# Will this change to a Trainium2 kernel pass its check?

The kernel runs 3 model parts in a row (glmedge, zamba, falcon3) on the 8 cores of one Trainium2 chip. It is written with Tile and Bass and kept as a source tree under src/, which a build step joins into one file. The check builds it, runs it in the instruction-level simulator with the race detector on, and compares the outputs with a reference. The source before the change passes.

## The change

~~~diff
--- a/src/common/arena.py
+++ b/src/common/arena.py
@@ -21,8 +21,11 @@
         return self.tensors[name]
 class Bank:
     def __init__(self, k, name, handle):
-        self.k, self.name = k, name
+        self.k, self.name, self.handle = k, name, handle
         self.f32, self.bf = handle[:], handle[:].bitcast(BF)
+    def resume(self):
+        self.k.now.used.setdefault(self.name, self.handle[:])
+        return self
     def free(self, *marks):
         self.k.last(self.name, *marks)
         self.k.held.discard(self.name)
--- a/src/common/ctx.py
+++ b/src/common/ctx.py
@@ -8,7 +8,7 @@
         engines = (nc.tensor, nc.scalar, nc.vector, nc.gpsimd)
         self.lanes = [Lane(tc, eng, name) for eng, name in zip(engines, ("pe", "act", "dve", "pool"))]
         self.pe, self.act, self.dve, self.pool = self.lanes
-        self.sp, self.now, self.held, self.qkv = nc.sync, None, set(), {}
+        self.sp, self.now, self.held, self.qkv, self.acc = nc.sync, None, set(), {}, None
         self.arena = Arena(nc, stack)
         self.stream = Stream(self)
         self.mm = Ring(self, self.arena.banks[0:4])
--- a/src/common/lanes.py
+++ b/src/common/lanes.py
@@ -31,7 +31,10 @@
             span = self.spans.setdefault(name, {})
             span.update((i, lane.count) for i, lane in enumerate(self.k.lanes) if lane.count > before[i])
     def ends_of(self, name):
-        return self.ends.get(name) or [(self.k.lanes[i], count) for i, count in self.spans[name].items()]
+        if name in self.ends:
+            return self.ends[name]
+        span = self.spans.get(name) or {i: lane.count for i, lane in enumerate(self.k.lanes) if lane.count}
+        return [(self.k.lanes[i], count) for i, count in span.items()]
 @contextmanager
 def section(k, name):
     for lane in k.lanes:
--- /dev/null
+++ b/src/common/warm.py
@@ -0,0 +1,7 @@
+def warm(k, n):
+    bank, taps = k.mm.hold(k.pe), k.t("cbias")
+    wide = taps[:].unsqueeze(1).broadcast_to([128, 4, 128])
+    for _ in range(n):
+        mm = k.pe.matmul(bank.f32.rearrange("p (a b) -> p a b", a=4), lhsT=k.t("ident")[:], rhs=wide, start=True, stop=True)
+    bank.free(k.pe.tick(mm))
+
--- a/src/glmedge/ffn.py
+++ b/src/glmedge/ffn.py
@@ -4,17 +4,18 @@
 def stats(k, b):
     r = k.t(f"r2{b}")[:, 0:1]
     k.now.post(f"r2{b}", norms.gathered(k, r, k.t(f"x1g{b}")[:, :, 256:258], c.D, c.EPS))
-def half(k, b, n):
-    t, now, r = k.t, k.now, k.t(f"r2{b}")[:, 0:1]
-    sil, part = t(f"sil{n}"), t(f"hid{b % 2}")[:, 384 * n : 384 * n + 384]
-    gate, full = product(k, b, f"wg{n}")
+def gate(k, b, n):
+    now, bank, full = k.now, *product(k, b, f"wg{n}")
     k.act.wait(full, *now.get(f"r2{b}"), *now.get(f"sil{n} read"))
-    ready = k.act.tick(k.act.activation(sil[:], gate.f32[:, 0:384], ACTF.Silu, scale=r))
-    gate.free(ready)
-    up, full = product(k, b, f"wu{n}")
-    k.dve.wait(full, ready, *now.get(f"hid{b % 2}{n} read"))
-    ready = k.dve.tick(k.dve.scalar_tensor_tensor(part, up.f32[:, 0:384], r, sil[:], ALU.mult, ALU.mult))
-    up.free(ready)
+    ready = k.act.tick(k.act.activation(k.t(f"sil{n}")[:], bank.f32[:, 0:384], ACTF.Silu, scale=k.t(f"r2{b}")[:, 0:1]))
+    bank.free(ready)
+    now.post(f"sil{n}", ready)
+def up(k, b, n):
+    now, bank, full = k.now, *product(k, b, f"wu{n}")
+    part = k.t(f"hid{b % 2}")[:, 384 * n : 384 * n + 384]
+    k.dve.wait(full, *now.get(f"sil{n}"), *now.get(f"r2{b}"), *now.get(f"hid{b % 2}{n} read"))
+    ready = k.dve.tick(k.dve.scalar_tensor_tensor(part, bank.f32[:, 0:384], k.t(f"r2{b}")[:, 0:1], k.t(f"sil{n}")[:], ALU.mult, ALU.mult))
+    bank.free(ready)
     now.post(f"sil{n} read", ready)
     now.post(f"hid{b % 2}{n}", ready)
     k.last(f"x1g{b}", full, *now.get(f"r2{b}"))
--- a/src/glmedge/qkv.py
+++ b/src/glmedge/qkv.py
@@ -9,10 +9,9 @@
         mm = k.pe.matmul(k.qkv[b].f32, lhsT=hT[:, 8 * h + ch, :], rhs=w[:, ch, :], start=h == ch == 0, stop=h == 1 and ch == 7)
     full = k.pe.tick(mm)
     k.last(f"wqkv{h}", full)
-    if h:
-        split(k, b, k.qkv[b], full)
-def split(k, b, bank, full):
-    t = k.t
+    k.now.post(f"qkv{b}", full)
+def split(k, b):
+    t, bank, full = k.t, k.qkv[b], k.now.get(f"qkv{b}")[0]
     r = t(f"r1{b}")[:, 0:1]
     heads, qkb = bank.f32[:, 0:384].rearrange("p (h e) -> p h e", h=3), t(f"qkb{b % 2}")
     k.act.wait(full, *k.now.get(f"r1{b}"), *k.now.get("rot0 read"))
--- a/src/schedule.py
+++ b/src/schedule.py
@@ -50,69 +50,74 @@
             do(enter.stats, b)
             do(qkv.products, b, 0)
         do(qkv.products, 0, 1)
+        do(qkv.split, 0)
         do(qkv.products, 1, 1)
         do(qkv.columns, 0)
         do(attend.scores, 0)
+        do(qkv.split, 1)
         do(attend.weigh, 0)
         do(qkv.products, 2, 1)
+        do(attend.turn, 0)
         do(qkv.columns, 1)
-        do(attend.turn, 0)
+        do(attend.mix, 0)
         do(attend.scores, 1)
-        do(attend.mix, 0)
+        do(qkv.split, 2)
         do(attend.weigh, 1)
         do(qkv.columns, 2)
+        do(attend.turn, 1)
         do(attend.scores, 2)
-        do(attend.turn, 1)
+        do(attend.mix, 1)
         do(attend.weigh, 2)
-        do(attend.mix, 1)
         do(attend.turn, 2)
         do(attend.mix, 2)
     for b in BLOCKS:
         x.gather(t(f"mixg{b}")[:].rearrange("p r h t -> p r (h t)"), t(f"mixs{b}")[:].rearrange("p h t -> p (h t)"))
     for b in BLOCKS:
         with section(k, f"project{b}") as do:
-            if b == 0:
-                do(project.product, 0)
-            if b < 2:
-                do(project.product, b + 1)
+            do(project.product, b)
             do(project.pack, b)
         x.gather(t(f"x1g{b}")[:], t(f"pay{b}")[:])
     issue("loads3", [k.stream.hold("x1g0"), *load.ffn(k, 1), *load.down(k), *load2.constants(k), *load2.first(k), *load2.gate(k)])
     issue("loads4", [*load3.keys(k, 0), *load3.keys(k, 1)])
     with section(k, "ffn01") as do:
         do(ffn.stats, 0)
-        do(ffn.half, 0, 0)
+        do(ffn.gate, 0, 0)
+        do(ffn.up, 0, 0)
         do(ffn.stats, 1)
-        do(ffn.half, 1, 0)
+        do(ffn.gate, 1, 0)
+        do(ffn.up, 1, 0)
         do(ffn.turn, 0, 0)
-        do(ffn.half, 0, 1)
+        do(ffn.gate, 0, 1)
+        do(ffn.up, 0, 1)
         do(ffn.turn, 1, 0)
-        do(ffn.half, 1, 1)
+        do(ffn.gate, 1, 1)
         do(ffn.turn, 0, 1)
+        do(ffn.up, 1, 1)
         do(down.product, 0)
         do(ffn.turn, 1, 1)
         do(ffn.stats, 2)
-        do(ffn.half, 2, 0)
+        do(ffn.gate, 2, 0)
+        do(ffn.up, 2, 0)
         do(down.product, 1)
         do(ffn.turn, 2, 0)
     for b in (0, 1):
         x.scatter(t(f"recv{b}")[:, :, 0:256], t(f"part{b % 2}")[:, :, 0:256])
     with section(k, "ffn2") as do:
         do(down.leave, 0)
-        do(ffn.half, 2, 1)
+        do(ffn.gate, 2, 1)
         do(down.pack, 0)
+        do(ffn.up, 2, 1)
+    x.gather(t("x1g0")[:], t("pay0")[:])
+    with section(k, "down2") as do:
         do(ffn.turn, 2, 1)
         do(down.product, 2)
         do(down.leave, 1)
         do(down.pack, 1)
-    x.gather(t("x1g0")[:], t("pay0")[:])
     x.scatter(t("recv2")[:, :, 0:256], t("part0")[:, :, 0:256])
     x.gather(t("x1g1")[:], t("pay1")[:])
-    for b in (0, 1):
-        x.rows(0, b, t(f"res2{b}")[:])
     setup.start(k)
     setup3.constants(k)
-    issue("loads5", [*load2.out(k), *load3.constants(k), *load3.products(k), *load3.out(k)])
+    issue("loads5", [k.stream.hold("x1g1"), *load2.out(k), *load3.constants(k), *load3.products(k), *load3.out(k)])
 def layer2(k):
     t, x, issue = k.t, k.exchange, k.stream.issue
     with section(k, "first") as do:
@@ -159,34 +164,36 @@
         do(scan.links, 1, 0)
         do(taps.weigh, 2)
         do(gate.leave, 0)
+        do(inproj.gate, 2)
         do(hand.hand)
     x.gather(t("h3g")[:], t("pay3")[:])
-    x.rows(1, 0, t("res30")[:])
+    for b in (0, 1):
+        x.rows(0, b, t(f"res2{b}")[:])
     with section(k, "products3") as do:
-        do(inproj.gate, 2)
         do(steps.sums, 2)
         do(taps.shift, 2)
-        do(keys.keys, 0)
-        do(qkv3.products)
-    x.gather(t("q3g")[:], t("q3s")[:])
-    issue("loads6", [*load3.keys(k, 2), *load3.values(k)])
-    setup3.zeros(k)
-    with section(k, "ssm1") as do:
         do(scan.mix, 1, 0)
         do(scan.fades, 1, 1)
         do(scan.links, 1, 1)
+        do(qkv3.products)
+    x.gather(t("q3g")[:], t("q3s")[:])
+    x.rows(1, 0, t("res30")[:])
+    issue("loads6", load3.values(k))
+    setup3.zeros(k)
+    with section(k, "ssm1") as do:
+        do(scan.mix, 1, 1)
+        do(gate.combine, 1)
         do(taps.columns, 2)
         do(steps.rows, 2)
+        do(keys.keys, 0)
         do(keys.keys, 1)
-        do(scan.mix, 1, 1)
-        do(gate.combine, 1)
         do(scan.fades, 2, 0)
         do(scan.links, 2, 0)
         do(gate.turn, 1)
         do(steps.values, 2)
         do(gate.out, 1)
     x.scatter(t("recv1")[:], t("part1")[:])
-    issue("loads7", load3.keys(k, 3))
+    issue("loads7", [*load3.keys(k, 2), *load3.keys(k, 3)])
     for b in BLOCKS:
         x.store(0, b)
     with section(k, "scan2") as do:
--- a/src/zamba/gate.py
+++ b/src/zamba/gate.py
@@ -4,8 +4,8 @@
 def combine(k, b):
     t, now, m = k.t, k.now, k.t("m")[:]
     k.dve.wait(*now.get("acc"), *now.get("vskip"), *now.get("m read"))
-    summed = k.dve.tick(k.dve.tensor_tensor(m, now.acc.f32, t("vskip")[:], ALU.add))
-    now.acc.free(summed)
+    summed = k.dve.tick(k.dve.tensor_tensor(m, k.acc.resume().f32, t("vskip")[:], ALU.add))
+    k.acc.free(summed)
     now.post("vskip read", summed)
     k.dve.wait(summed, *now.get(f"sz{b % 2}"))
     gated = k.dve.tick(k.dve.tensor_tensor(m, m, t(f"sz{b % 2}")[:], ALU.mult))
--- a/src/zamba/scan.py
+++ b/src/zamba/scan.py
@@ -36,11 +36,10 @@
 def mix(k, b, r):
     t, now, i = k.t, k.now, ring(b, r)
     mask = t(f"mask{i}")
-    if r == 0:
-        now.acc = k.mm.hold(k.pe)
+    k.acc = k.mm.hold(k.pe) if r == 0 else k.acc.resume()
     k.pe.wait(*now.get(f"mask{i}"), *now.get(f"vdt{r}"))
     for h in range(8):
-        out = now.acc.f32[:, h * 64 : (h + 1) * 64]
+        out = k.acc.f32[:, h * 64 : (h + 1) * 64]
         mm = k.pe.matmul(out, lhsT=mask[:, h, :], rhs=t("vdt")[:, r, h, :], start=r == h == 0, stop=r == b and h == 7)
     full = k.pe.tick(mm)
     now.post(f"mask{i} read", full)
~~~

## Review

The change moves sections and adds Bank.resume, k.acc and a new src/common/warm.py. Which waits and tile lifetimes does src/common/lanes.py build, and how does a section collect the tiles it used?

~~~text
$ cat -n src/common/lanes.py | sed -n '1,80p'
1	from contextlib import contextmanager
2	class Lane:
3	    def __init__(self, tc, eng, name):
4	        self.eng, self.sem = eng, tc.alloc_semaphore(name)
5	        self.start()
6	    def __getattr__(self, name):
7	        return getattr(self.eng, name)
8	    def start(self):
9	        self.count, self.seen = 0, {}
10	    def tick(self, inst):
11	        inst.then_inc(self.sem, 1)
12	        self.count += 1
13	        return self, self.count
14	    def wait(self, *marks):
15	        for lane, count in filter(None, marks):
16	            if self.seen.get(id(lane), 0) < count:
17	                self.eng.wait_ge(lane.sem, count)
18	                self.seen[id(lane)] = count
19	class Section:
20	    def __init__(self, k):
21	        self.k, self.used, self.ends, self.spans, self.marks = k, {}, {}, {}, {}
22	        self.stage = set()
23	    def post(self, name, *marks):
24	        self.marks[name] = marks
25	    def get(self, name):
26	        return self.marks.get(name, ())
27	    def do(self, stage, *args):
28	        before, self.stage = [lane.count for lane in self.k.lanes], set()
29	        stage(self.k, *args)
30	        for name in self.stage:
31	            span = self.spans.setdefault(name, {})
32	            span.update((i, lane.count) for i, lane in enumerate(self.k.lanes) if lane.count > before[i])
33	    def ends_of(self, name):
34	        return self.ends.get(name) or [(self.k.lanes[i], count) for i, count in self.spans[name].items()]
35	@contextmanager
36	def section(k, name):
37	    for lane in k.lanes:
38	        lane.start()
39	    done, k.now = {}, Section(k)
40	    with k.tc.tile_critical(name=name, done=done):
41	        yield k.now.do
42	        for lane in k.lanes:
43	            if lane.count:
44	                done[lane.sem, lane.count] = []
45	        for tensor, whole in k.now.used.items():
46	            for lane, count in k.now.ends_of(tensor):
47	                done.setdefault((lane.sem, count), []).append(whole)
48	    k.now = None
~~~

src/common/lanes.py lines 19-48 show marks are per section, get returns an empty tuple for an absent mark (lines 25-26), and tile ends come from last or from stage spans (lines 33-47). How do Bank, the ring of banks and tile placement work in src/common/arena.py?

~~~text
$ cat -n src/common/arena.py | sed -n '1,80p'
1	from concourse import mybir
2	from src.common.types import BF, F32, P
3	KB = 1024
4	BASE, SIZE = 16512, 212_800
5	class Arena:
6	    def __init__(self, nc, stack):
7	        self.nc, self.tensors, self.spans = nc, {}, {}
8	        left = nc._sbuf_addr_for_side("left")
9	        stack.enter_context(nc.sbuf_tensor("arena", [P, BASE - left + SIZE], mybir.dt.uint8))
10	        self.banks = [nc.alloc_psum_tensor(f"bank{i}", [P, 512], F32) for i in range(8)]
11	    def place(self, name, offset, shape, dtype=BF):
12	        size = 4 if dtype == F32 else 2
13	        for n in shape[1:]:
14	            size *= n
15	        assert offset % 32 == 0 and offset + size <= SIZE, (name, offset, size)
16	        assert name not in self.tensors, name
17	        self.spans[name] = (offset, offset + size)
18	        self.tensors[name] = self.nc.alloc_sbuf_tensor_at(name, list(shape), dtype, offset=BASE + offset)
19	        return self.tensors[name]
20	    def __getitem__(self, name):
21	        return self.tensors[name]
22	class Bank:
23	    def __init__(self, k, name, handle):
24	        self.k, self.name = k, name
25	        self.f32, self.bf = handle[:], handle[:].bitcast(BF)
26	    def free(self, *marks):
27	        self.k.last(self.name, *marks)
28	        self.k.held.discard(self.name)
29	class Ring:
30	    def __init__(self, k, banks):
31	        self.k, self.banks, self.turn = k, banks, 0
32	    def hold(self, lane):
33	        handle = self.banks[self.turn % len(self.banks)]
34	        self.turn += 1
35	        name = handle.name
36	        assert name not in self.k.held, f"{name} is still in use"
37	        self.k.held.add(name)
38	        self.k.now.used[name] = handle[:]
39	        lane.wait(*self.k.now.ends.get(name, ()))
40	        return Bank(self.k, name, handle)
~~~

How does src/common/ctx.py define t, last, the held set and the rings that hold banks?

~~~text
$ cat -n src/common/ctx.py | sed -n '1,70p'
1	from src.common.arena import Arena, Ring
2	from src.common.lanes import Lane
3	from src.common.stream import Stream
4	class Ctx:
5	    def __init__(self, tc, ins, outs, stack):
6	        nc = tc.nc
7	        self.tc, self.nc, self.ins, self.outs, self.stack = tc, nc, ins, outs, stack
8	        engines = (nc.tensor, nc.scalar, nc.vector, nc.gpsimd)
9	        self.lanes = [Lane(tc, eng, name) for eng, name in zip(engines, ("pe", "act", "dve", "pool"))]
10	        self.pe, self.act, self.dve, self.pool = self.lanes
11	        self.sp, self.now, self.held, self.qkv = nc.sync, None, set(), {}
12	        self.arena = Arena(nc, stack)
13	        self.stream = Stream(self)
14	        self.mm = Ring(self, self.arena.banks[0:4])
15	        self.tr = Ring(self, self.arena.banks[4:6])
16	        self.sm = Ring(self, self.arena.banks[6:8])
17	    def t(self, name):
18	        if self.now:
19	            self.now.used[name] = self.arena[name][:]
20	            self.now.stage.add(name)
21	        return self.arena[name]
22	    def last(self, name, *marks):
23	        self.now.ends[name] = marks
~~~

What is the order of sections, stages, collectives and loads in src/schedule.py lines 1-80 before the change?

~~~text
$ cat -n src/schedule.py | sed -n '1,80p'
1	from src.common import consts
2	from src.common import plan as m
3	from src.common.exchange import Exchange
4	from src.common.lanes import section
5	from src.common.types import BF
6	from src.falcon3 import attend as attend3
7	from src.falcon3 import hand, keys
8	from src.falcon3 import load as load3
9	from src.falcon3 import out as out3
10	from src.falcon3 import plan as plan3
11	from src.falcon3 import qkv as qkv3
12	from src.falcon3 import setup as setup3
13	from src.glmedge import attend, down, enter, ffn, load, project, qkv
14	from src.glmedge import plan as plan1
15	from src.zamba import gate, inproj, scan, setup, steps, taps
16	from src.zamba import load as load2
17	from src.zamba import plan as plan2
18	BLOCKS = range(3)
19	def run(k):
20	    place(k)
21	    with k.tc.manual_schedule():
22	        start(k)
23	        layer1(k)
24	        layer2(k)
25	def place(k):
26	    consts.place(k, m.CONST)
27	    plan1.place(k.arena)
28	    plan2.place(k.arena)
29	    plan3.place(k.arena)
30	    k.y = [[k.nc.dram_tensor(f"y{layer}_{b}", [128, 8, 256], BF)[:] for b in BLOCKS] for layer in range(2)]
31	def start(k):
32	    t = k.t
33	    k.sp_id, k.pool_id, k.dve_id = k.sp.partition_id(), k.pool.partition_id(), k.dve.partition_id()
34	    issue = k.stream.issue
35	    issue("constants", load.constants(k), k.act)
36	    issue("loads1", [*load.block(k, 0), *load.attention(k, 0), *load.block(k, 1), *load.block(k, 2), *load.attention(k, 1)])
37	    issue("loads2", [*load.out(k), *load.residual(k), *load.ffn(k, 0)])
38	    consts.build(k)
39	    qkv.double(k)
40	    for b in BLOCKS:
41	        k.pool.memset(t(f"pay{b}")[:], 0.0)
42	    buffers = [t(f"{name}{b}")[:] for name in ("mixg", "x1g", "recv") for b in BLOCKS] + [t(n)[:] for n in ("h3g", "q3g", "m3g", "y3g")]
43	    k.exchange = Exchange(k, buffers + k.y[0] + k.y[1], 25)
44	def layer1(k):
45	    t, x, issue = k.t, k.exchange, k.stream.issue
46	    with section(k, "attention") as do:
47	        do(consts.columns, 26)
48	        for b in BLOCKS:
49	            do(enter.columns, b)
50	            do(enter.stats, b)
51	            do(qkv.products, b, 0)
52	        do(qkv.products, 0, 1)
53	        do(qkv.products, 1, 1)
54	        do(qkv.columns, 0)
55	        do(attend.scores, 0)
56	        do(attend.weigh, 0)
57	        do(qkv.products, 2, 1)
58	        do(qkv.columns, 1)
59	        do(attend.turn, 0)
60	        do(attend.scores, 1)
61	        do(attend.mix, 0)
62	        do(attend.weigh, 1)
63	        do(qkv.columns, 2)
64	        do(attend.scores, 2)
65	        do(attend.turn, 1)
66	        do(attend.weigh, 2)
67	        do(attend.mix, 1)
68	        do(attend.turn, 2)
69	        do(attend.mix, 2)
70	    for b in BLOCKS:
71	        x.gather(t(f"mixg{b}")[:].rearrange("p r h t -> p r (h t)"), t(f"mixs{b}")[:].rearrange("p h t -> p (h t)"))
72	    for b in BLOCKS:
73	        with section(k, f"project{b}") as do:
74	            if b == 0:
75	                do(project.product, 0)
76	            if b < 2:
77	                do(project.product, b + 1)
78	            do(project.pack, b)
79	        x.gather(t(f"x1g{b}")[:], t(f"pay{b}")[:])
80	    issue("loads3", [k.stream.hold("x1g0"), *load.ffn(k, 1), *load.down(k), *load2.constants(k), *load2.first(k), *load2.gate(k)])
~~~

The changed schedule shows that mix 1,0 leaves its bank held across two sections. src/common/arena.py line 36 refuses a second hold of a held bank, and free overwrites ends at line 27. The hazards are a ring collision and stale bank ends. How do fades, links and mix in src/zamba/scan.py order masks, and how is ring computed?

~~~text
$ cat -n src/zamba/scan.py | sed -n '1,60p'
1	from src.common.types import ACTF, ALU, P
2	def ring(b, r):
3	    return (b * (b + 1) // 2 + r) % 2
4	def fades(k, b, r):
5	    t, now, runT, i = k.t, k.now, k.t("runT"), ring(b, r)
6	    fade = t(f"fade{i}")
7	    k.pe.wait(*now.get(f"runT{b}"))
8	    for q in range(2):
9	        bank = k.sm.hold(k.pe)
10	        heads = bank.f32.rearrange("p (h t) -> p h t", h=4)
11	        for h in range(4):
12	            pick = lambda name: t(name)[:, 4 * q + h : 4 * q + h + 1].broadcast_to([72, P])
13	            k.pe.matmul(heads[:, h, :], lhsT=pick("sel"), rhs=runT[:, b, :], start=h == 0, stop=False)
14	            mm = k.pe.matmul(heads[:, h, :], lhsT=runT[:, r, :], rhs=pick("nsel"), start=False, stop=r < b and h == 3)
15	        if r == b:
16	            later = t("fbias")[:].unsqueeze(1).broadcast_to([P, 4, P])
17	            mm = k.pe.matmul(heads, lhsT=t("ident")[:], rhs=later, start=False, stop=True)
18	        full = k.pe.tick(mm)
19	        k.act.wait(full, *now.get(f"fade{i} read"))
20	        ready = k.act.tick(k.act.activation(fade[:, 4 * q : 4 * q + 4, :], heads, ACTF.Exp))
21	        bank.free(ready)
22	    now.post(f"fade{i}", ready)
23	def links(k, b, r):
24	    t, now, i, bank = k.t, k.now, ring(b, r), k.tr.hold(k.pe)
25	    k.pe.wait(*now.get(f"pgT{b}"))
26	    full = k.pe.tick(k.pe.matmul(bank.f32[:, 0:P], lhsT=t("pgT")[:, 0, r, :], rhs=t("pgT")[:, 1, b, :], start=True, stop=True))
27	    k.act.wait(full, *now.get("link read"))
28	    ready = k.act.tick(k.act.copy(t("link")[:], bank.f32[:, 0:P]))
29	    bank.free(ready)
30	    k.dve.wait(ready, *now.get(f"fade{i}"), *now.get(f"mask{i} read"))
31	    both = t("link")[:].unsqueeze(1).broadcast_to([P, 8, P])
32	    ready = k.dve.tick(k.dve.tensor_tensor(t(f"mask{i}")[:], t(f"fade{i}")[:], both, ALU.mult))
33	    now.post("link read", ready)
34	    now.post(f"fade{i} read", ready)
35	    now.post(f"mask{i}", ready)
36	def mix(k, b, r):
37	    t, now, i = k.t, k.now, ring(b, r)
38	    mask = t(f"mask{i}")
39	    if r == 0:
40	        now.acc = k.mm.hold(k.pe)
41	    k.pe.wait(*now.get(f"mask{i}"), *now.get(f"vdt{r}"))
42	    for h in range(8):
43	        out = now.acc.f32[:, h * 64 : (h + 1) * 64]
44	        mm = k.pe.matmul(out, lhsT=mask[:, h, :], rhs=t("vdt")[:, r, h, :], start=r == h == 0, stop=r == b and h == 7)
45	    full = k.pe.tick(mm)
46	    now.post(f"mask{i} read", full)
47	    now.post("acc", full)
~~~

links and mix in src/zamba/scan.py lines 23-47 order mask0 and mask1. How does split in src/glmedge/qkv.py release its bank, and what marks does it set?

~~~text
$ cat -n src/glmedge/qkv.py | sed -n '1,60p'
1	from src.common.types import ACTF, ALU, P
2	from src.glmedge import config as c
3	def products(k, b, h):
4	    hT, w = k.t(f"hT{b}"), k.t(f"wqkv{h}")
5	    if h == 0:
6	        k.qkv[b] = k.mm.hold(k.pe)
7	    k.pe.wait(*k.now.get(f"hT{b} half{h}"))
8	    for ch in range(8):
9	        mm = k.pe.matmul(k.qkv[b].f32, lhsT=hT[:, 8 * h + ch, :], rhs=w[:, ch, :], start=h == ch == 0, stop=h == 1 and ch == 7)
10	    full = k.pe.tick(mm)
11	    k.last(f"wqkv{h}", full)
12	    if h:
13	        split(k, b, k.qkv[b], full)
14	def split(k, b, bank, full):
15	    t = k.t
16	    r = t(f"r1{b}")[:, 0:1]
17	    heads, qkb = bank.f32[:, 0:384].rearrange("p (h e) -> p h e", h=3), t(f"qkb{b % 2}")
18	    k.act.wait(full, *k.now.get(f"r1{b}"), *k.now.get("rot0 read"))
19	    near = k.act.tick(k.act.activation(t("rot0")[:], heads[:, :, 0:64], ACTF.Copy, scale=r))
20	    k.act.wait(*k.now.get(f"qkb{b % 2} read"))
21	    far = k.act.tick(k.act.activation(qkb[:, :, 64:128], heads[:, :, 64:128], ACTF.Copy, scale=r))
22	    v = k.act.tick(k.act.activation(t("v1")[:, b, :], bank.f32[:, 384:512], ACTF.Copy, scale=r))
23	    bank.free(v)
24	    k.now.post(f"v1{b}", v)
25	    k.dve.wait(near, *k.now.get(f"qkb{b % 2} read"))
26	    k.now.post(f"qkb{b % 2}", far, turn(k, qkb[:, :, 0:64], t("cos2")[:, b, :], t("sin1")[:, b, :]))
27	def turn(k, out, cos, sin):
28	    src, rot1, rot2 = k.t("rot0")[:], k.t("rot1")[:], k.t("rot2")[:]
29	    pairs = lambda a: a.rearrange("p h (i two) -> p h i two", two=2)
30	    wide = lambda a: a.unsqueeze(1).broadcast_to([P, 3, 32])
31	    tt = k.dve.tensor_tensor
32	    k.dve.wait(*k.now.get("rot read"))
33	    tt(rot1, src, cos.unsqueeze(1).broadcast_to([P, 3, 64]), ALU.mult)
34	    tt(rot2[:, :, :, 0], pairs(src)[:, :, :, 1], wide(sin), ALU.mult)
35	    read = k.dve.tick(tt(rot2[:, :, :, 1], pairs(src)[:, :, :, 0], wide(sin), ALU.mult))
36	    k.now.post("rot0 read", read)
37	    k.dve.wait(read)
38	    tt(pairs(out)[:, :, :, 0], pairs(rot1)[:, :, :, 0], rot2[:, :, :, 0], ALU.subtract)
39	    done = k.dve.tick(tt(pairs(out)[:, :, :, 1], pairs(rot1)[:, :, :, 1], rot2[:, :, :, 1], ALU.add))
40	    k.now.post("rot read", done)
41	    return done
42	def columns(k, b):
43	    bank, qkb = k.tr.hold(k.pe), k.t(f"qkb{b % 2}")
44	    k.pe.wait(*k.now.get(f"qkb{b % 2}"))
45	    for h in range(3):
46	        flip = k.pe.transpose(bank.bf[:, h * P : (h + 1) * P], qkb[:, h, :], k.t("ident")[:])
47	    full = k.pe.tick(flip)
48	    k.now.post(f"qkb{b % 2} read", full)
49	    k.act.wait(full)
50	    ready = k.act.tick(k.act.copy(k.t("qkT")[:, :, b, :], bank.bf[:, 0:384].rearrange("p (h t) -> p h t", h=3)))
51	    bank.free(ready)
52	    k.now.post(f"qkT{b}", ready)
53	def double(k):
54	    for i in range(2):
55	        k.pool.tensor_copy(k.t("cos2")[:].rearrange("p b (i two) -> p b i two", two=2)[:, :, :, i], k.t("cos1")[:])
~~~

Which banks and waits do scores, weigh, turn and mix use in src/glmedge/attend.py?

~~~text
$ cat -n src/glmedge/attend.py | sed -n '1,75p'
1	from src.common.types import ACTF, ALU, P, X
2	from src.glmedge import config as c
3	def scores(k, b):
4	    t, now, qkT, i = k.t, k.now, k.t("qkT"), b % 2
5	    n, prob, probn = (b + 1) * P, k.t(f"prob{i}"), k.t(f"probn{i}")
6	    top, neg, tot, inv = (t(f"soft{i}")[:, o : o + 2] for o in (0, 2, 4, 6))
7	    banks = [k.mm.hold(k.pe), k.mm.hold(k.pe)] if b == 2 else [k.sm.hold(k.pe)] * 2
8	    parts = [bank.f32[:, 0:n] if b == 2 else bank.f32[:, h * n : (h + 1) * n] for h, bank in enumerate(banks)]
9	    k.pe.wait(*now.get(f"qkT{b}"))
10	    for h, s in enumerate(parts):
11	        k.pe.matmul(s, lhsT=qkT[:, h, b, :], rhs=qkT[:, 2, 0 : b + 1, :], start=True, stop=False)
12	        full = k.pe.tick(k.pe.matmul(s[:, b * P : n], lhsT=t("ident")[:], rhs=t("cbias")[:], start=False, stop=True))
13	    k.dve.wait(full, *now.get(f"softmax{i} over"))
14	    for h, s in enumerate(parts):
15	        high = k.dve.tick(k.dve.reduce_max(top[:, h : h + 1], s, X))
16	    k.dve.wait(high)
17	    negated = k.dve.tick(k.dve.tensor_scalar(neg, top, -c.SCALE, None, ALU.mult))
18	    k.act.wait(negated, *now.get(f"softmax{i} over"))
19	    for h, s in enumerate(parts):
20	        exp = k.act.tick(k.act.activation(prob[:, h, 0:n], s, ACTF.Exp, bias=neg[:, h : h + 1], scale=c.SCALE, accum_out=tot[:, h : h + 1]))
21	    for bank in {bank.name: bank for bank in banks}.values():
22	        bank.free(exp)
23	    now.post(f"exp{b}", exp)
24	def weigh(k, b):
25	    now, i, n = k.now, b % 2, (b + 1) * P
26	    tot, inv = (k.t(f"soft{i}")[:, o : o + 2] for o in (4, 6))
27	    k.dve.wait(*now.get(f"exp{b}"))
28	    over = k.dve.tick(k.dve.reciprocal(inv, tot))
29	    k.dve.wait(over, *now.get(f"probn{i} read"))
30	    for h in range(2):
31	        scaled = k.dve.tick(k.dve.tensor_scalar(k.t(f"probn{i}")[:, h, 0:n], k.t(f"prob{i}")[:, h, 0:n], inv[:, h : h + 1], None, ALU.mult))
32	    now.post(f"softmax{i} over", scaled)
33	    now.post(f"probn{i}", scaled)
34	def turn(k, b):
35	    bank, i = k.tr.hold(k.pe), b % 2
36	    probn, flip = k.t(f"probn{i}"), bank.bf[:, 0 : 6 * P].rearrange("p (h r t) -> p h r t", h=2, r=3)
37	    k.pe.wait(*k.now.get(f"probn{i}"))
38	    for h in range(2):
39	        for r in range(b + 1):
40	            last = k.pe.transpose(flip[:, h, r, :], probn[:, h, r * P : (r + 1) * P], k.t("ident")[:])
41	    full = k.pe.tick(last)
42	    k.now.post(f"probn{i} read", full)
43	    k.act.wait(full, *k.now.get(f"probT{i} read"))
44	    ready = k.act.tick(k.act.copy(k.t(f"probT{i}")[:, :, 0 : b + 1, :], flip[:, :, 0 : b + 1, :]))
45	    bank.free(ready)
46	    k.now.post(f"probT{i}", ready)
47	def mix(k, b):
48	    t, bank, i = k.t, k.mm.hold(k.pe), b % 2
49	    probT, mixed = t(f"probT{i}"), bank.f32[:, 0:256].rearrange("p (h t) -> p h t", h=2)
50	    k.pe.wait(*k.now.get(f"probT{i}"), *k.now.get(f"v1{b}"))
51	    for h in range(2):
52	        for r in range(b + 1):
53	            mm = k.pe.matmul(mixed[:, h, :], lhsT=t("v1")[:, r, :], rhs=probT[:, h, r, :], start=r == 0, stop=r == b)
54	    full = k.pe.tick(mm)
55	    k.now.post(f"probT{i} read", full)
56	    k.act.wait(full)
57	    ready = k.act.tick(k.act.copy(t(f"mixs{b}")[:], mixed))
58	    bank.free(ready)
59	    k.last(f"mixs{b}", ready)
~~~

Which banks does taps.shift hold, and which tiles do weigh, shift and columns read and write in src/zamba/taps.py?

~~~text
$ cat -n src/zamba/taps.py | sed -n '1,60p'
1	from src.common.types import ACTF, ALU, P
2	from src.zamba import config as c
3	def weigh(k, b):
4	    now, u, out = k.now, k.t(f"u{b % 2}"), k.t(f"tapped{b % 2}")
5	    ready = [*now.get(f"u{b % 2} narrow"), *now.get(f"u{b % 2} wide"), *now.get(f"tapped{b % 2} read")]
6	    marks = []
7	    for j, lane in enumerate((k.dve, k.pool, k.dve, k.dve)):
8	        lane.wait(*ready)
9	        marks.append(lane.tick(lane.tensor_tensor(out[:, j, :], u[:], k.t("taps")[:, j, :], ALU.mult)))
10	    now.post(f"tapped{b % 2}", *marks)
11	    now.post(f"u{b % 2} read", *marks)
12	def shift(k, b):
13	    t, now = k.t, k.now
14	    tapped = t(f"tapped{b % 2}")
15	    shifts = [(t(f"shift{j}"), tapped[:, j, :]) for j in range(3)] + [(t("ident"), tapped[:, 3, :])]
16	    if b:
17	        before = t(f"tapped{(b + 1) % 2}")
18	        shifts += [(t(f"back{j}"), before[:, j, :]) for j in range(3)]
19	    for first, n, name in ((c.VAL, 128, "pg"), (0, c.VAL, "val")):
20	        bank = k.mm.hold(k.pe)
21	        k.pe.wait(*now.get(f"tapped{b % 2}"))
22	        for i, (move, src) in enumerate(shifts):
23	            mm = k.pe.matmul(bank.f32[:, 0:n], lhsT=move[:], rhs=src[:, first : first + n], start=i == 0, stop=i == len(shifts) - 1)
24	        full = k.pe.tick(mm)
25	        k.act.wait(full, *now.get(f"{name} read"))
26	        ready = k.act.tick(k.act.activation(t(name)[:], bank.f32[:, 0:n], ACTF.Silu))
27	        bank.free(ready)
28	        now.post(name, ready)
29	    now.post(f"tapped{(b + 1) % 2} read", full)
30	def columns(k, b):
31	    bank = k.tr.hold(k.pe)
32	    k.pe.wait(*k.now.get("pg"))
33	    for i in range(2):
34	        flip = k.pe.transpose(bank.bf[0:64, i * P : (i + 1) * P], k.t("pg")[:, 64 * i : 64 * i + 64], k.t("ident")[:])
35	    full = k.pe.tick(flip)
36	    k.now.post("pg read", full)
37	    k.dve.wait(full)
38	    ready = k.dve.tick(k.dve.tensor_copy(k.t("pgT")[:, :, b, :], bank.bf[0:64, 0:256].rearrange("p (i t) -> p i t", i=2)))
39	    bank.free(ready)
40	    k.now.post(f"pgT{b}", ready)
~~~

How many banks of the mm ring does qkv3.products hold while the accumulator of block 1 stays held?

~~~text
$ cat -n src/falcon3/qkv.py | sed -n '1,60p'
1	from concourse import bass
2	from src.common import norms
3	from src.common.types import ACTF, ALU, P
4	from src.falcon3 import config as c
5	def products(k):
6	    t, x, bank = k.t, k.t("h3g"), k.mm.hold(k.pe)
7	    r = t("r5")[0 : c.SEQ, 0:1]
8	    factor = norms.gathered(k, r, x[0 : c.SEQ, :, 64:66], c.D, c.EPS)
9	    for ch in range(c.CHUNKS):
10	        j = ch % 2 * c.SEQ
11	        mm = k.pe.matmul(bank.f32[0 : c.SEQ, :], lhsT=x[:, ch // 2, j : j + c.SEQ], rhs=t("w3")[:, ch, :], start=ch == 0, stop=ch == c.CHUNKS - 1)
12	    full = k.pe.tick(mm)
13	    k.act.wait(full, factor)
14	    ready = k.act.tick(k.act.activation(t("q3s")[:], bank.f32[0 : c.SEQ, :], ACTF.Copy, scale=r))
15	    bank.free(ready)
16	    k.last("q3s", ready)
17	def turned(k):
18	    t, pair = k.t, lambda lane_id: bass.ds(lane_id // 2 * 2, 2)
19	    v = k.pool.tick(k.pool.tensor_copy(t("own3")[:], t("q3g")[:, pair(k.pool_id), 384:512]))
20	    src = t("q3g")[:, pair(k.dve_id), 0:384].rearrange("p g (h e) -> p g h e", h=3)
21	    parts = []
22	    for i, name in enumerate(("cos3", "sin3")):
23	        parts.append(t(f"turn{i}")[:].rearrange("p (g h) e -> p g h e", h=3))
24	        for g in range(2):
25	            wide = t(name)[:].unsqueeze(1).broadcast_to([c.SEQ, 3, P])
26	            ready = k.dve.tick(k.dve.tensor_tensor(parts[i][:, g], src[:, g], wide, ALU.mult))
27	    (cos, sin), qr, kr = parts, t("qr"), t("kr")
28	    k.dve.wait(ready)
29	    k.dve.tensor_tensor(qr[:, :, 0, :], cos[:, :, 0, :], sin[:, :, 1, :], ALU.subtract)
30	    k.dve.tensor_tensor(qr[:, :, 1, :], cos[:, :, 1, :], sin[:, :, 0, :], ALU.add)
31	    k.dve.tensor_tensor(kr[:, 0, :], cos[:, 0, 2, :], sin[:, 1, 2, :], ALU.subtract)
32	    ready = k.dve.tick(k.dve.tensor_tensor(kr[:, 1, :], cos[:, 1, 2, :], sin[:, 0, 2, :], ALU.add))
33	    k.now.post("turned", ready, v)
34	def columns(k):
35	    t, half, bank = k.t, k.t("half")[:], k.tr.hold(k.pe)
36	    q = bank.f32[:, 0:64].rearrange("p (e g b) -> p e g b", e=2, g=2)
37	    kn = bank.f32[:, 64:96].rearrange("p (e b) -> p e b", e=2)
38	    v = bank.f32[0 : c.MINE, 96:352]
39	    k.pe.wait(*k.now.get("turned"))
40	    for e in range(2):
41	        for g in range(2):
42	            k.pe.matmul(q[:, e, g, :], lhsT=t("qr")[:, g, e, :], rhs=half, start=True, stop=True)
43	        k.pe.matmul(kn[:, e, :], lhsT=t("kr")[:, e, :], rhs=half, start=True, stop=True)
44	    full = k.pe.tick(k.pe.matmul(v, lhsT=half, rhs=t("own3")[:], start=True, stop=True))
45	    k.dve.wait(full)
46	    k.dve.tensor_copy(t("kTn")[:], kn)
47	    diag = t("qbd")[:].rearrange("p e j (i s) -> p e j i s", s=c.STEP)
48	    for e in range(2):
49	        src = q[:, e].rearrange("p g (j i) -> p j i g", i=c.EACH)
50	        k.dve.tensor_copy(diag[:, e, :, :, 0:2], src)
51	        ready = k.dve.tick(k.dve.tensor_copy(t("qall")[:, e, :, 0:8].rearrange("p j (i g) -> p j i g", g=2), src))
52	    k.act.wait(ready)
53	    vn = k.act.tick(k.act.copy(t("vn")[:], v))
54	    bank.free(vn)
55	    k.now.post("columns", ready)
56	    k.now.post("vn", vn)
~~~

Which ring and tiles does keys.keys use, given that key block 0 moves into section ssm1?

~~~text
$ cat -n src/falcon3/keys.py | sed -n '1,40p'
1	from src.common.types import P
2	def keys(k, piece):
3	    kc, kT, marks = k.t(f"kc{piece % 2}"), k.t(f"kT{piece // 2}"), []
4	    for pair in range(2):
5	        bank = k.tr.hold(k.pe)
6	        for b in range(2):
7	            for e in range(2):
8	                for j in range(2):
9	                    at = ((b * 2 + e) * 2 + j) * P
10	                    flip = k.pe.transpose(bank.bf[:, at : at + P], kc[:, 2 * pair + b, j, e * P : (e + 1) * P], k.t("ident")[:])
11	        full = k.pe.tick(flip)
12	        lane, copy = ((k.dve, k.dve.tensor_copy), (k.act, k.act.copy))[pair]
13	        at = piece % 2 * 4 + 2 * pair
14	        lane.wait(full)
15	        marks.append(lane.tick(copy(kT[:, at : at + 2, :, :], bank.bf.rearrange("p (b e s) -> p b e s", b=2, e=2))))
16	        bank.free(marks[-1])
17	    k.now.post(f"kT{piece}", *marks)
18	    k.last(f"kc{piece % 2}", full)
~~~

How do combine, turn, out and leave order m, sz and the accumulator in src/zamba/gate.py?

~~~text
$ cat -n src/zamba/gate.py | sed -n '1,50p'
1	from src.common import norms, partial, payload
2	from src.common.types import ALU, F32, P
3	from src.zamba import config as c
4	def combine(k, b):
5	    t, now, m = k.t, k.now, k.t("m")[:]
6	    k.dve.wait(*now.get("acc"), *now.get("vskip"), *now.get("m read"))
7	    summed = k.dve.tick(k.dve.tensor_tensor(m, now.acc.f32, t("vskip")[:], ALU.add))
8	    now.acc.free(summed)
9	    now.post("vskip read", summed)
10	    k.dve.wait(summed, *now.get(f"sz{b % 2}"))
11	    gated = k.dve.tick(k.dve.tensor_tensor(m, m, t(f"sz{b % 2}")[:], ALU.mult))
12	    now.post(f"sz{b % 2} read", gated)
13	    k.pool.wait(gated, *now.get("mb read"))
14	    half = k.pool.tick(k.pool.tensor_copy(t("mb")[:], m))
15	    square = norms.squares(k, t("ss4")[:, 0:1], m, gated, *now.get("ss read"))
16	    now.post("m read", half, square)
17	    now.post("ss", square)
18	    now.post("mb", half)
19	def turn(k, b):
20	    t, now = k.t, k.now
21	    read, ready = payload.flip(k, t("mT")[:], t("mb")[:], t("gains")[:, 22:26], *now.get("mb"), *now.get("mT read"))
22	    now.post("mb read", read)
23	    now.post("mT", ready)
24	def out(k, b):
25	    t, now, name = k.t, k.now, f"part{b % 2}"
26	    full, ends = partial.product(k, name, t("mT"), "wo2", c.OCH, *now.get("mT"))
27	    now.post("mT read", full)
28	    k.dve.wait(*now.get("ss"))
29	    stat = k.dve.tick(k.dve.tensor_copy(t(name)[:, :, 256:258].bitcast(F32), t("ss4")[:, 0:1].unsqueeze(1).broadcast_to([P, 8, 1])))
30	    now.post("ss read", stat)
31	    k.last(name, *ends, stat)
32	def leave(k, b):
33	    t, recv = k.t, k.t(f"recv{b}")
34	    r = t(f"r4{b}")[:, 0:1]
35	    factor = norms.gathered(k, r, recv[:, :, 256:258], c.INNER, c.EPS)
36	    bank, full = partial.total_pe(k, recv)
37	    k.last(f"recv{b}", full, factor)
38	    k.dve.wait(full, factor)
39	    ready = k.dve.tick(k.dve.scalar_tensor_tensor(t(f"res3{b}")[:], bank.f32[:, 0:256], r, t(f"res2{b}")[:], ALU.mult, ALU.add))
40	    bank.free(ready)
41	    k.now.post(f"res3{b}", ready)
~~~

Attention holds banks 0-2 for qkv, 3 for mix 0, 0 and 1 for scores 2, 2 for mix 1, after the matching splits free them, so no collision. In products3 taps.shift takes two banks, mix 1,0 one, qkv3.products one; the frees do not touch the accumulator. Which marks link up and turn in src/glmedge/ffn.py?

~~~text
$ cat -n src/glmedge/ffn.py | sed -n '1,50p'
1	from src.common import norms
2	from src.common.types import ACTF, ALU, P
3	from src.glmedge import config as c
4	def stats(k, b):
5	    r = k.t(f"r2{b}")[:, 0:1]
6	    k.now.post(f"r2{b}", norms.gathered(k, r, k.t(f"x1g{b}")[:, :, 256:258], c.D, c.EPS))
7	def half(k, b, n):
8	    t, now, r = k.t, k.now, k.t(f"r2{b}")[:, 0:1]
9	    sil, part = t(f"sil{n}"), t(f"hid{b % 2}")[:, 384 * n : 384 * n + 384]
10	    gate, full = product(k, b, f"wg{n}")
11	    k.act.wait(full, *now.get(f"r2{b}"), *now.get(f"sil{n} read"))
12	    ready = k.act.tick(k.act.activation(sil[:], gate.f32[:, 0:384], ACTF.Silu, scale=r))
13	    gate.free(ready)
14	    up, full = product(k, b, f"wu{n}")
15	    k.dve.wait(full, ready, *now.get(f"hid{b % 2}{n} read"))
16	    ready = k.dve.tick(k.dve.scalar_tensor_tensor(part, up.f32[:, 0:384], r, sil[:], ALU.mult, ALU.mult))
17	    up.free(ready)
18	    now.post(f"sil{n} read", ready)
19	    now.post(f"hid{b % 2}{n}", ready)
20	    k.last(f"x1g{b}", full, *now.get(f"r2{b}"))
21	def product(k, b, name):
22	    x, w, bank = k.t(f"x1g{b}"), k.t(name), k.mm.hold(k.pe)
23	    for ch in range(c.CHUNKS):
24	        j = ch % 2 * P
25	        mm = k.pe.matmul(bank.f32[:, 0:384], lhsT=x[:, ch // 2, j : j + P], rhs=w[:, ch, :], start=ch == 0, stop=ch == c.CHUNKS - 1)
26	    full = k.pe.tick(mm)
27	    k.last(name, full)
28	    return bank, full
29	def turn(k, b, n):
30	    now, bank, hid = k.now, k.tr.hold(k.pe), k.t(f"hid{b % 2}")
31	    k.pe.wait(*now.get(f"hid{b % 2}{n}"))
32	    for i in range(3):
33	        first = 384 * n + i * P
34	        flip = k.pe.transpose(bank.bf[:, i * P : (i + 1) * P], hid[:, first : first + P], k.t("ident")[:])
35	    full = k.pe.tick(flip)
36	    now.post(f"hid{b % 2}{n} read", full)
37	    k.act.wait(full, *now.get(f"hidT{b % 2} read"))
38	    ready = k.act.tick(k.act.copy(k.t(f"hidT{b % 2}")[:, 3 * n : 3 * n + 3, :], bank.bf[:, 0:384].rearrange("p (i t) -> p i t", t=P)))
39	    bank.free(ready)
40	    now.post(f"hidT{b % 2}{n}", ready)
~~~

In src/glmedge/ffn.py, turn (lines 29-40) waits for the hid mark where its section has one, and names hid and hidT through k.t, which enters them in used. Left unread are, among others, src/common/norms.py, src/common/payload.py and the internals of tile_critical. Does the whole check agree that the moved stages stay ordered?

## Verdict

1. The change moves stages between sections, splits ffn.half, keeps the block 1 accumulator held from products3 to ssm1, and delays rows and key loads.
2. Bank collision: arena.py line 36 refuses a held bank. After mix 1,0, qkv3.products takes one bank before combine 1 frees the accumulator; keys, links and columns use tr, fades use sm. Bank.resume enters it in used, and without a free ends_of falls back to the final count of every lane whose count is not zero.
3. Attention: qkv holds banks 0-2, mix 0 takes 3, scores 2 takes 0 and 1, mix 1 takes 2. Each split has freed its bank earlier; the qkb and rot0 read marks remain.
4. ffn: up waits for the sil mark, r2 and hid read; gate waits for sil read. turn 2,1 in down2 finds no mark and relies on hid0 in used.
5. Masks: mix 1,0 reads mask1, links 1,1 writes mask0. fades 2,0 writes fade0's neighbour fade1, and links 2,0 writes mask1 a section later.
6. Loads: keys 2 overwrites kc0 after keys 0 in ssm1.
7. Open, among others: tile_critical internals, norms and payload; weighed as likely sound.

Forecast: passes.

## The check

~~~text
tile_stack_glmedge_zamba_falcon3.py: 41 modules, 1472 lines
Relative error of output 0 in the simulator: 4.263e-03
Relative error of output 1 in the simulator: 6.463e-03
Relative error of output 2 in the simulator: 7.217e-03
1 passed
~~~

## What the pass rests on

The changed kernel passed with relative errors up to 7.217e-03. src/falcon3/keys.py line 10 reads kc0 for pieces 0 and 2. Which tile does each key load in src/falcon3/load.py write, and where does the changed schedule issue the loads?

~~~text
$ grep -rnE 'def keys|kc|loads6|loads7|keys\.keys|load3\.keys' src
src/schedule.py:81:    issue("loads4", [*load3.keys(k, 0), *load3.keys(k, 1)])
src/schedule.py:181:    issue("loads6", load3.values(k))
src/schedule.py:188:        do(keys.keys, 0)
src/schedule.py:189:        do(keys.keys, 1)
src/schedule.py:196:    issue("loads7", [*load3.keys(k, 2), *load3.keys(k, 3)])
src/schedule.py:204:        do(keys.keys, 2)
src/schedule.py:209:        do(keys.keys, 3)
src/falcon3/plan.py:9:        a.place(f"kc{i}", m.CACHE_K + i * 4096, [P, 4, 2, c.HD])
src/falcon3/load.py:6:def keys(k, piece):
src/falcon3/load.py:8:    yield f"kc{piece % 2}", k.t(f"kc{piece % 2}")[:], past.rearrange("b (p j) e -> p b j e", j=2)
src/falcon3/keys.py:2:def keys(k, piece):
src/falcon3/keys.py:3:    kc, kT, marks = k.t(f"kc{piece % 2}"), k.t(f"kT{piece // 2}"), []
src/falcon3/keys.py:10:                    flip = k.pe.transpose(bank.bf[:, at : at + P], kc[:, 2 * pair + b, j, e * P : (e + 1) * P], k.t("ident")[:])
src/falcon3/keys.py:18:    k.last(f"kc{piece % 2}", full)
~~~

src/falcon3/load.py line 8 answers it: pieces 0 and 2 both load into kc0, and the changed schedule issues piece 2 at line 196, after keys.keys 0 at line 188. Does the check still pass when piece 2 is issued in loads6, ahead of that read?

The change moves keys.keys 0 into section ssm1 (src/schedule.py line 188) and moves the load of piece 2 from loads6 to loads7. Both pieces use the one tensor kc0. With piece 2 back in loads6 (line 181), the load would replace piece 0 before line 188 transposes it. The order of tile accesses would stay legal, so no race should appear, but kT0 would hold piece 2 keys in the place of piece 0, and output 2 should be wrong.

~~~diff
--- a/src/schedule.py
+++ b/src/schedule.py
@@ -178,7 +178,7 @@
         do(qkv3.products)
     x.gather(t("q3g")[:], t("q3s")[:])
     x.rows(1, 0, t("res30")[:])
-    issue("loads6", load3.values(k))
+    issue("loads6", [*load3.keys(k, 2), *load3.values(k)])
     setup3.zeros(k)
     with section(k, "ssm1") as do:
         do(scan.mix, 1, 1)
@@ -193,7 +193,7 @@
         do(steps.values, 2)
         do(gate.out, 1)
     x.scatter(t("recv1")[:], t("part1")[:])
-    issue("loads7", [*load3.keys(k, 2), *load3.keys(k, 3)])
+    issue("loads7", load3.keys(k, 3))
     for b in BLOCKS:
         x.store(0, b)
     with section(k, "scan2") as do:
~~~

Wrong values are likely: the build and the race detector should accept the kernel, outputs 0 and 1 should keep their errors, and output 2 should miss the reference because kT0 would hold piece 2 keys where piece 0 keys belong.

~~~text
tile_stack_glmedge_zamba_falcon3.py: 41 modules, 1472 lines
Relative error of output 0 in the simulator: 4.263e-03
Relative error of output 1 in the simulator: 6.463e-03
Relative error of output 2 in the simulator: 1.604e-01
E   AssertionError: relative error 1.603983e-01 > 2e-2 in output 2
E   assert 0.1603983139694267 < 0.02
1 failed
~~~

## Why

In src/falcon3/load.py line 8, key pieces 0 and 2 both load into kc0. The change moves keys.keys 0 into section ssm1 of src/schedule.py and the load of piece 2 from loads6 to loads7, so piece 0 is still in kc0 when keys.keys 0 transposes it. With piece 2 back in loads6, ahead of ssm1, the check reported no race, outputs 0 and 1 kept their errors, and output 2 rose from 7.217e-03 to 1.604e-01, above the limit of 2e-2. The runs do not isolate the other moves, such as the block 1 accumulator held from products3 to ssm1 or the split of ffn.half. In these runs, output 2 held where piece 2 was issued into kc0 after keys.keys 0, and failed where it was issued before.

Read before the verdict: src/common/lanes.py:1-80, src/common/arena.py:1-80, src/common/ctx.py:1-70, src/schedule.py:1-80, src/zamba/scan.py:1-60, src/glmedge/qkv.py:1-60, src/glmedge/attend.py:1-75, src/zamba/taps.py:1-60, src/falcon3/qkv.py:1-60, src/falcon3/keys.py:1-40, src/zamba/gate.py:1-50, src/glmedge/ffn.py:1-50.
